# Will this change to a Trainium2 kernel pass its check?

The kernel runs 3 model parts in a row (switch, bloom560, glmedge) on the 8 cores of one Trainium2 chip. It is written with Tile and Bass and kept as a source tree under src/, which a build step joins into one file. The check builds it, runs it in the instruction-level simulator with the race detector on, and compares the outputs with a reference. The source before the change passes.

## The change

~~~diff
--- a/src/common/stream.py
+++ b/src/common/stream.py
@@ -1,8 +1,10 @@
 from dataclasses import dataclass
+from math import prod
 from typing import Callable
 from src.common.kinds import P
 from src.common.order import after
 RING = 4
+AHEAD = 3 * 2 ** 18
 @dataclass
 class Load:
     slot: str
@@ -22,11 +24,16 @@
         self.sems = [env.tc.alloc_semaphore(f"stream{i}") for i in range(RING)]
         self.small = []
     def group(self, tiles, dmas, behind=None, queue="sync"):
-        sem = self.sems[self.turn % RING]
-        self.turn += 1
-        with self.env.tc.tile_critical(name="loads", done={(sem, 16 * len(dmas)): tiles}) as section:
-            for dst, src in dmas:
-                getattr(self.env.nc, queue).dma_start(out=dst, in_=src).then_inc(sem, 16)
+        ahead = min(RING, len(dmas), max(2, AHEAD // max(2 * prod(src.shape) for _, src in dmas)))
+        sems = [self.sems[(self.turn + i) % RING] for i in range(ahead)]
+        self.turn += ahead
+        done = {(sem, 16 * len(dmas[i::ahead])): tiles for i, sem in enumerate(sems)}
+        engine = getattr(self.env.nc, queue)
+        with self.env.tc.tile_critical(name="loads", done=done) as section:
+            for i, (dst, src) in enumerate(dmas):
+                if i >= ahead:
+                    engine.wait_ge(sems[i % ahead], 16 * (i // ahead))
+                engine.dma_start(out=dst, in_=src).then_inc(sems[i % ahead], 16)
         if behind is not None:
             after(self.env, section, behind)
     def later(self, tile, dmas):
--- a/src/schedule.py
+++ b/src/schedule.py
@@ -111,7 +111,7 @@
     bl_inputs.spread_bias(env, b)
     bl_qkv.clear_queries(env, b)
     bl_qkv.also(env, b, lambda link: sw_combine.home(env, t, link))
-    keep_warm(env, 14)
+    keep_warm(env, 12)
     env.enter("bl.qkv")
     rest_of_v = bl_qkv.project(env, b)
     env.enter("bl.attn")
~~~

## Review

The change splits the loads of one group over several semaphores in src/common/stream.py and cuts keep_warm from 14 to 12 in src/schedule.py. What does the whole of src/common/stream.py do with its semaphores, turns, queues and waits, and which calls reach group?

~~~text
$ cat -n src/common/stream.py | sed -n '1,80p'
1	from dataclasses import dataclass
2	from typing import Callable
3	from src.common.kinds import P
4	from src.common.order import after
5	RING = 4
6	@dataclass
7	class Load:
8	    slot: str
9	    window: str
10	    source: Callable
11	    part: tuple = (0, None)
12	    base: int = 0
13	def matrix(name, tile=None):
14	    def source(env):
15	        w = env.ins[name]
16	        w = w[:, :] if tile is None else w[tile, :, :]
17	        return w.rearrange("(k p) c -> p k c", p=P)
18	    return source
19	class Stream:
20	    def __init__(self, env, loads):
21	        self.env, self.loads, self.tiles, self.turn = env, loads, {}, 0
22	        self.sems = [env.tc.alloc_semaphore(f"stream{i}") for i in range(RING)]
23	        self.small = []
24	    def group(self, tiles, dmas, behind=None, queue="sync"):
25	        sem = self.sems[self.turn % RING]
26	        self.turn += 1
27	        with self.env.tc.tile_critical(name="loads", done={(sem, 16 * len(dmas)): tiles}) as section:
28	            for dst, src in dmas:
29	                getattr(self.env.nc, queue).dma_start(out=dst, in_=src).then_inc(sem, 16)
30	        if behind is not None:
31	            after(self.env, section, behind)
32	    def later(self, tile, dmas):
33	        self.small.append((tile, dmas))
34	    def small_loads(self):
35	        dmas, sem = [dma for _, dmas in self.small for dma in dmas], self.env.tc.alloc_semaphore("small")
36	        with self.env.tc.tile_critical(name="small", done={(sem, 16 * len(dmas)): [tile for tile, _ in self.small]}):
37	            for dst, src in dmas:
38	                self.env.nc.gpsimd.dma_start(out=dst, in_=src).then_inc(sem, 16)
39	    def open(self, window, behind=None):
40	        for load in self.loads:
41	            if load.window == window:
42	                self.group([self.tile(load.slot)], self.dmas(load), behind)
43	    def tile(self, slot):
44	        if slot not in self.tiles:
45	            self.tiles[slot] = self.env.sb(slot)
46	        return self.tiles[slot]
47	    def dmas(self, load):
48	        src, dst, (first, last) = load.source(self.env), self.tile(load.slot), load.part
49	        return [(dst[:, k - load.base, :], src[:, k, :]) for k in range(first, last or src.shape[1])]
50	    def early(self, slot, window):
51	        for load in self.loads:
52	            if (load.slot, load.window) == (slot, window):
53	                for dst, src in self.dmas(load):
54	                    self.env.nc.sync.dma_start(out=dst, in_=src)
55	    def __getitem__(self, slot):
56	        return self.tiles[slot]
~~~

Lines 24 to 31 give the old group one semaphore per turn modulo RING of 4, with no wait inside the section; the changed section waits on its own semaphores. Callers outside the class were not shown. Which lines in src/ call group, open or early, use tile_critical or done, or name keep_warm?

~~~text
$ grep -rnE '\.group\(|\.open\(|\.early\(|tile_critical|keep_warm|Stream\(|Load\(|done=' src
src/bloom/norm.py:3:from src.common.linear import evacuate, keep_warm
src/bloom/norm.py:32:    keep_warm(env, 6, "wide")
src/bloom/inputs.py:6:    Load("bl_up", "experts, late", matrix("bloom560_w_up"), (0, 7)),
src/bloom/inputs.py:7:    Load("bl_up", "gather", matrix("bloom560_w_up"), (7, 8)),
src/bloom/inputs.py:8:    Load("bl_down", "bl.qkv", matrix("bloom560_w_down"), (0, 12)),
src/bloom/inputs.py:9:    Load("bl_down", "bl.hot", matrix("bloom560_w_down"), (12, 16)),
src/bloom/inputs.py:30:    env.w.group([tail] + [b["w" + n] for n in "qkv"], dmas)
src/bloom/inputs.py:33:    env.w.group([b["wo"][0]], [(b["wo"][0][:, n, :], rows(env.ins["bloom560_w_o"], env.half * (4 * P * D) + n * P * D, [[D, P], [1, D]]))
src/bloom/inputs.py:37:    env.w.group([b["rows"]], [(b["rows"][0:1, i, :], rows(env.ins[f"bloom560_b_{name}"], 0, [[D, 1], [1, D]]))
src/bloom/mlp.py:48:            env.w.open("bl.hot", made)
src/bloom/mlp.py:81:    env.w.open("gl.hidden", env.arrived(env.g["all"][:, 512:1024]))
src/bloom/project.py:6:from src.common.linear import keep_warm
src/bloom/project.py:32:    keep_warm(env, 6, "wide")
src/bloom/project.py:34:    keep_warm(env, 2, "wide")
src/bloom/qkv.py:20:    env.w.open("bl.qkv", env.note())
src/switch/inputs.py:6:    Load("sw_gate", "start", matrix("switch_w_gate", 0)),
src/switch/inputs.py:7:    Load("sw_up", "start", matrix("switch_w_up", 0)),
src/switch/inputs.py:8:    Load("sw_down", "start", matrix("switch_w_down", 0), (0, 4)),
src/switch/inputs.py:9:    Load("sw_down", "sw.proj", matrix("switch_w_down", 0), (4, 8)),
src/switch/inputs.py:10:    Load("sw_down", "experts", matrix("switch_w_down", 0), (8, 12)),
src/switch/inputs.py:23:        env.w.group([raw], [(raw[:], env.ins["switch_w_" + name][:, :].rearrange("(p k) c -> p k c", p=P))], behind)
src/switch/inputs.py:35:    env.w.group([mine], [dma for i in range(2) for dma in (
src/switch/inputs.py:38:    env.w.group([t["own"]], own_rows(env, "switch_x", D, t["own"]))
src/switch/inputs.py:44:    env.w.group([t["gates"], t["gown"], t["gm_row"]], [
src/switch/combine.py:17:        env.w.early("sw_down", "experts")
src/switch/qkv.py:3:from src.common.linear import accumulate, evacuate, keep_warm
src/switch/qkv.py:23:    keep_warm(env, 12, "half")
src/switch/qkv.py:31:    keep_warm(env, 2, "half")
src/switch/qkv.py:37:    keep_warm(env, 6, "half")
src/schedule.py:10:from src.common.linear import keep_warm, spread
src/schedule.py:58:    env.w.open("start")
src/schedule.py:78:    env.w.open("sw.proj", env.note())
src/schedule.py:79:    keep_warm(env, 3, "low")
src/schedule.py:83:    keep_warm(env, 6, "half")
src/schedule.py:86:    keep_warm(env, 18)
src/schedule.py:91:    env.w.open("experts", env.note())
src/schedule.py:94:    env.w.open("experts, late")
src/schedule.py:97:    env.w.open("gather", env.note())
src/schedule.py:114:    keep_warm(env, 14)
src/schedule.py:123:    env.w.open("bl.proj", env.note())
(53 lines in all)
~~~

The same reading of src/common/stream.py leaves open what the libraries do with the done mapping: whether counts are relative, when a semaphore is cleared, and who waits. Which lines in lib/concourse define tile_critical and handle done?

~~~text
$ grep -rnE 'tile_critical|\bdone\b' lib/concourse
(library or docs, not printed)
~~~

In src/ the callers of group include src/bloom/inputs.py and src/switch/inputs.py, but 53 lines matched and only 40 printed. The library search pointed to lib/concourse/tile_rust.pyi line 849, where done takes a mapping of semaphore and count to tiles. Are these counts relative to the section, must its semaphores start at zero, and when is one reset?

~~~text
$ cat -n lib/concourse/tile_rust.pyi | sed -n '845,924p'
(library or docs, not printed)
~~~

The stub lines show the done argument's type alone, so counts and resets stay unanswered: section-relative or cumulative, several keys per tile, a wait inside the body. Which pages and lines in docs/ explain done and tile_critical?

~~~text
$ grep -rnE 'done=|`done`|tile_critical' docs
(library or docs, not printed)
~~~

The search pointed to docs/trainium-docs/programming-models/02-tile.md lines 118 to 160: a listed tile counts as done once every key that lists it has its value, and values count from the entry to the section. How are raw waits inside a body, shared by sections and DMA queues, counted, and what must be true before a semaphore is shared?

~~~text
$ cat -n docs/trainium-docs/programming-models/02-tile.md | sed -n '116,172p'
(library or docs, not printed)
~~~

02-tile.md lines 147 and 157 showed that values count from the entry, that the count at entry of a listed semaphore is added to the body's own wait_ge, and that an increment made by this core waits for the previous section on its semaphore; line 161 has a body refused at the build when its increments are countable and do not come to the largest listed value. Which shapes, queues and lists reach group from both inputs files, and what do after and rows do?

~~~text
$ grep -rnE '\.group\(|dmas|queue=|def (after|rows|own_rows|arrived|note|sb|keep_warm)|add_manual_dep|nc\.sync\.|local_sem|wait_ge|done=' src
src/bloom/inputs.py:25:    tail, dmas = b["tail"], []
src/bloom/inputs.py:28:        dmas += folded_from(env, "bloom560_w_" + name, P, w[:].rearrange("p k c -> p (k c)"),
src/bloom/inputs.py:30:    env.w.group([tail] + [b["w" + n] for n in "qkv"], dmas)
src/bloom/inputs.py:33:    env.w.group([b["wo"][0]], [(b["wo"][0][:, n, :], rows(env.ins["bloom560_w_o"], env.half * (4 * P * D) + n * P * D, [[D, P], [1, D]]))
src/bloom/inputs.py:37:    env.w.group([b["rows"]], [(b["rows"][0:1, i, :], rows(env.ins[f"bloom560_b_{name}"], 0, [[D, 1], [1, D]]))
src/bloom/qkv.py:31:    def rows(self, name, part, n):
src/switch/inputs.py:19:        env.nc.sync.dma_start(out=x[:], in_=rows(env.ins["switch_x"], env.half * (P * D) + 2 * i * P * D, [[D, P], [1, D]]))
src/switch/inputs.py:23:        env.w.group([raw], [(raw[:], env.ins["switch_w_" + name][:, :].rearrange("(p k) c -> p k c", p=P))], behind)
src/switch/inputs.py:28:        load = env.nc.sync.dma_start(out=table[0:64, :], in_=rows(bias, at, [[1, 64], [1, width + 64]]))
src/switch/inputs.py:35:    env.w.group([mine], [dma for i in range(2) for dma in (
src/switch/inputs.py:38:    env.w.group([t["own"]], own_rows(env, "switch_x", D, t["own"]))
src/switch/inputs.py:39:def own_rows(env, name, width, tile):
src/switch/inputs.py:44:    env.w.group([t["gates"], t["gown"], t["gm_row"]], [
src/common/arena.py:49:    def sbuf(self, name):
src/common/pipe.py:33:                self.engine(engine).wait_ge(*mark)
src/common/pipe.py:40:                env.nc.tensor.wait_ge(env.pipe_sem(("step", place, engine, self.set)), before + i + 1)
src/common/pipe.py:46:        with self.env.tc.tile_critical(name=self.name, done=done):
src/common/pipe.py:65:                    self.env.nc.tensor.wait_ge(*ends[i - len(self.banks)])
src/common/stream.py:24:    def group(self, tiles, dmas, behind=None, queue="sync"):
src/common/stream.py:27:        with self.env.tc.tile_critical(name="loads", done={(sem, 16 * len(dmas)): tiles}) as section:
src/common/stream.py:28:            for dst, src in dmas:
src/common/stream.py:32:    def later(self, tile, dmas):
src/common/stream.py:33:        self.small.append((tile, dmas))
src/common/stream.py:35:        dmas, sem = [dma for _, dmas in self.small for dma in dmas], self.env.tc.alloc_semaphore("small")
src/common/stream.py:36:        with self.env.tc.tile_critical(name="small", done={(sem, 16 * len(dmas)): [tile for tile, _ in self.small]}):
src/common/stream.py:37:            for dst, src in dmas:
src/common/stream.py:42:                self.group([self.tile(load.slot)], self.dmas(load), behind)
src/common/stream.py:47:    def dmas(self, load):
src/common/stream.py:53:                for dst, src in self.dmas(load):
src/common/stream.py:54:                    self.env.nc.sync.dma_start(out=dst, in_=src)
src/common/kinds.py:14:def rows(tensor, offset, pattern):
src/common/order.py:4:def rows_of(tokens, parity):
src/common/order.py:7:def after(env, late, early, sync=True, why="order by hand"):
src/common/order.py:10:    env.tc.add_manual_dep(late, early.ins.name, mybir.DependencyInfo(kind, mybir.DependencyReason.DATA), reason=why)
src/common/vectors.py:12:        tile, row, dmas = self.env.sb(rows_slot), 0, []
src/common/vectors.py:14:            dmas.append((tile[row:row + k, :], self.env.ins[name][:].rearrange("(k p) -> k p", p=P)))
src/common/vectors.py:16:        self.env.w.later(tile, dmas)
src/common/env.py:29:    def arrived(self, tile):
src/common/env.py:32:    def note(self):
src/common/env.py:35:    def sb(self, name):
(47 lines in all)
~~~

The search showed callers in src/bloom/inputs.py lines 30, 33, 37 and src/switch/inputs.py lines 23, 35, 38, 44; no printed group call passes queue. Shapes and what after does were not shown beyond add_manual_dep in order.py line 10. What does src/bloom/inputs.py put in dmas, in shape, in count and in overlap of destinations?

~~~text
$ cat -n src/bloom/inputs.py | sed -n '1,60p'
1	from src.bloom.config import D, KQ, MASKED, NEW, SPAN, TAIL
2	from src.common.kinds import ALU, F32, P, rows
3	from src.common.linear import accumulate, spread
4	from src.common.stream import Load, matrix
5	BL_LOADS = [
6	    Load("bl_up", "experts, late", matrix("bloom560_w_up"), (0, 7)),
7	    Load("bl_up", "gather", matrix("bloom560_w_up"), (7, 8)),
8	    Load("bl_down", "bl.qkv", matrix("bloom560_w_down"), (0, 12)),
9	    Load("bl_down", "bl.hot", matrix("bloom560_w_down"), (12, 16)),
10	]
11	def clear_folded(env, b):
12	    for key, slot in (("tail", "bl_tail"), ("ga", "bl_ga"), ("ba", "bl_ba")):
13	        b[key] = env.sb(slot)
14	        env.nc.gpsimd.memset(b[key][:], 0.0)
15	def folded_from(env, name, width, first, second):
16	    src, run, left = env.ins[name], KQ * width, (D - NEW - TAIL * KQ) * width
17	    return [(first, rows(src, 0, [[run, P], [1, run]])),
18	            (second[0:TAIL, 0:run], rows(src, NEW * width, [[run, TAIL], [1, run]])),
19	            (second[TAIL:TAIL + 1, 0:left], rows(src, NEW * width + TAIL * run, [[run, 1], [1, left]]))]
20	def load_norm(env, b):
21	    for name in ("ga", "ba"):
22	        v = b[name]
23	        env.w.later(v, folded_from(env, f"bloom560_{name[0]}_a", 1, v[:, 0, :], v[:, 1, :]))
24	def load_folded(env, b):
25	    tail, dmas = b["tail"], []
26	    for i, name in enumerate("qkv"):
27	        w = b["w" + name] = env.sb("bl_w" + name)
28	        dmas += folded_from(env, "bloom560_w_" + name, P, w[:].rearrange("p k c -> p (k c)"),
29	                            tail[:, i, :, :].rearrange("p k c -> p (k c)"))
30	    env.w.group([tail] + [b["w" + n] for n in "qkv"], dmas)
31	def load_wo(env, b):
32	    b["wo"] = [env.sb(f"bl_wo{who}") for who in range(2)]
33	    env.w.group([b["wo"][0]], [(b["wo"][0][:, n, :], rows(env.ins["bloom560_w_o"], env.half * (4 * P * D) + n * P * D, [[D, P], [1, D]]))
34	                               for n in range(4)])
35	def load_rows(env, b):
36	    b["rows"] = env.sb("bl_rows")
37	    env.w.group([b["rows"]], [(b["rows"][0:1, i, :], rows(env.ins[f"bloom560_b_{name}"], 0, [[D, 1], [1, D]]))
38	                              for i, name in enumerate(("o", "down"))])
39	def spread_bias(env, b):
40	    b["bdown"] = env.sb("bl_bdown")
41	    spread(env, b["bdown"], b["rows"][0:1, 1, :], ("act", "dve"))
42	def fold_bias(env, b):
43	    nc = env.nc
44	    ps = env.ps("low", [P, 4], F32)
45	    for i, name in enumerate("qkv"):
46	        parts = (b["w" + name][:], b["tail"][:, i, :, :])
47	        accumulate(env, ps[:, i:i + 1], (
48	            (w[:, k, :], b["ba"][:, j, k:k + 1]) for j, w in enumerate(parts) for k in range(KQ)))
49	        bias = b["b_" + name] = env.sb("bl_b" + name)
50	        nc.vector.tensor_tensor(out=bias[:], in0=ps[:, i:i + 1], in1=env.vec["bloom560_b_" + name], op=ALU.add)
51	    nc.vector.tensor_scalar(out=b["b_q"][:], in0=b["b_q"][:], scalar1=0.125, scalar2=None, op0=ALU.mult)
52	def fold_weights(env, b):
53	    nc, gain = env.nc, env.sb("bl_ga32")
54	    nc.vector.tensor_copy(out=gain[:], in_=b["ga"][:])
55	    for i, name in enumerate("qkv"):
56	        w, tail = b["w" + name], env.sb("bl_fold")
57	        for k in range(KQ):
58	            nc.scalar.mul(out=tail[:, k, :], in_=b["tail"][:, i, k, :], mul=gain[:, 1, k:k + 1])
59	            nc.vector.scalar_tensor_tensor(out=w[:, k, :], in0=w[:, k, :], scalar=gain[:, 0, k:k + 1], in1=tail[:, k, :],
60	                                           op0=ALU.mult, op1=ALU.add)
~~~

Lines 15 to 41 show nine separate destinations in load_folded, differing in tile, in rows or in the slice i of tail, all tiles listed together, and four and two in load_wo and load_rows, each count at least two. The type rows returns stays open. In src/schedule.py, which work stands around each load window, and what follows keep_warm at line 114?

~~~text
$ cat -n src/schedule.py | sed -n '48,127p'
48	    sw_inputs.load_weights(env, t, "v", sent)
49	    sw_inputs.load_tables(env, t, sent)
50	    sw_qkv.gained_weights(env, t, "qk", env.nc.vector)
51	    busiest = sw_route.Busiest(env, t)
52	    busiest.masks()
53	    t["gm"] = env.sb("sw_gm")
54	    spread(env, t["gm"], t["gm_row"], ("act", "act"))
55	    sw_inputs.spread_table(env, t["bias_a"], BIAS_A)
56	    sw_inputs.load_own(env, t, sw_qkv.first_half(env, t))
57	    late = env.vec.load(LATE, "v_late_rows")
58	    env.w.open("start")
59	    env.consts.rest()
60	    sw_attend.prepare(env, t)
61	    sw_qkv.gained_weights(env, t, "v", env.nc.gpsimd)
62	    bl_inputs.clear_folded(env, b)
63	    bl_inputs.load_norm(env, b)
64	    env.enter("sw.qkv")
65	    rest_of_q = sw_qkv.second_half(env, t, (busiest.by_core, lambda: sw_inputs.spread_table(env, t["bias_b"], BIAS_B)))
66	    bl_inputs.load_slope(env, b)
67	    env.w.small_loads()
68	    env.consts.orders()
69	    sw_inputs.share_wo(env, t)
70	    env.enter("sw.attn")
71	    t["v"] = env.sb("sw_v")
72	    v = sw_qkv.values(env, t)
73	    sw_attend.attend(env, t, [lambda: (rest_of_q(), v[0]()), *v[1:]])
74	    sw_attend.swap(env, t)
75	    env.enter("sw.proj")
76	    sw_inputs.share_b(env, t)
77	    busiest.rounds()
78	    env.w.open("sw.proj", env.note())
79	    keep_warm(env, 3, "low")
80	    sw_route.load_most(env, t)
81	    sw_route.setup(env, t)
82	    sw_project.add_own(env, t)
83	    keep_warm(env, 6, "half")
84	    sw_project.project_out(env, t)
85	    sw_combine.first_tokens(env, t)
86	    keep_warm(env, 18)
87	    sw_project.scale(env, t)
88	    sw_combine.scale_gates(env, t)
89	    bl_inputs.load_rows(env, b)
90	    sw_combine.more_rounds(env, t)
91	    env.w.open("experts", env.note())
92	    bl_inputs.load_folded(env, b)
93	    bl_inputs.load_wo(env, b)
94	    env.w.open("experts, late")
95	    sw_combine.first_round(env, t, lambda: (sw_project.split(env, t), bl_inputs.alibi(env, b)))
96	    env.enter("sw.combine")
97	    env.w.open("gather", env.note())
98	    bl_qkv.open_share(env, t, b)
99	    sw_combine.turn_gates(env, t)
100	    env.vec.turn(LATE, late, "v_late")
101	    row = b["first_stats"] = bl_norm.FirstStats(env)
102	    sw_combine.output(env, t, row)
103	def bloom(env):
104	    t, b = env.t, env.b
105	    row = b["first_stats"]
106	    env.enter("bl.norm")
107	    bl_norm.first_norm(env, t, b, row)
108	    bl_qkv.share(env, b)
109	    bl_inputs.fold_bias(env, b)
110	    bl_inputs.fold_weights(env, b)
111	    bl_inputs.spread_bias(env, b)
112	    bl_qkv.clear_queries(env, b)
113	    bl_qkv.also(env, b, lambda link: sw_combine.home(env, t, link))
114	    keep_warm(env, 14)
115	    env.enter("bl.qkv")
116	    rest_of_v = bl_qkv.project(env, b)
117	    env.enter("bl.attn")
118	    bl_attend.open_swap(env, b)
119	    bl_output.clear(env, env.g)
120	    bl_attend.attend(env, b, rest_of_v)
121	    bl_attend.swap(env, b)
122	    env.enter("bl.proj")
123	    env.w.open("bl.proj", env.note())
124	    bl_project.open_link(env, b, env.g)
125	    bl_project.add_residual(env, t, b)
126	    keep_warm(env, 5, "wide")
127	    bl_project.project_out(env, b)
~~~

Lines 57 to 98 of src/schedule.py show start, sw.proj, experts, "experts, late" and gather opened amid switch work and bloom loads; what lies behind keep_warm at line 114 is bl_qkv.project, and its own body is not shown. In src/switch/inputs.py, do the groups at lines 23, 35, 38 and 44 hold overlapping destinations, lists below two, or sources whose shape is not plain?

~~~text
$ cat -n src/switch/inputs.py | sed -n '1,60p'
1	from src.common.kinds import P, rows
2	from src.common.order import PLACES, after
3	from src.common.stream import Load, matrix
4	from src.switch.config import BIAS_A, BIAS_B, D, EXPERTS, ROW, TILES
5	SW_LOADS = [
6	    Load("sw_gate", "start", matrix("switch_w_gate", 0)),
7	    Load("sw_up", "start", matrix("switch_w_up", 0)),
8	    Load("sw_down", "start", matrix("switch_w_down", 0), (0, 4)),
9	    Load("sw_down", "sw.proj", matrix("switch_w_down", 0), (4, 8)),
10	    Load("sw_down", "experts", matrix("switch_w_down", 0), (8, 12)),
11	]
12	def load_gain(env, t):
13	    t["g_a"] = env.sb("sw_ga")
14	    with env.nc.allow_non_contiguous_dma("a gain, six numbers a partition"):
15	        env.nc.scalar.dma_start(out=t["g_a"][:], in_=env.ins["switch_g_a"][:].rearrange("(p k) -> p k", p=P))
16	def load_tokens(env, t):
17	    t["x"] = [env.sb("sw_x") for _ in range(TILES // 2)]
18	    for i, x in enumerate(t["x"]):
19	        env.nc.sync.dma_start(out=x[:], in_=rows(env.ins["switch_x"], env.half * (P * D) + 2 * i * P * D, [[D, P], [1, D]]))
20	def load_weights(env, t, names, behind=None):
21	    for name in names:
22	        raw = t["raw_" + name] = env.sb("sw_raw_w")
23	        env.w.group([raw], [(raw[:], env.ins["switch_w_" + name][:, :].rearrange("(p k) c -> p k c", p=P))], behind)
24	def load_tables(env, t, behind):
25	    t["bias_a"], t["bias_b"] = env.sb("sw_bias_a"), env.sb("sw_bias_b")
26	    bias = env.ins["switch_pos_bias"]
27	    for table, at, width in ((t["bias_a"], env.half * ROW, BIAS_A), (t["bias_b"], 2 * ROW + 512 - env.half * 512, BIAS_B)):
28	        load = env.nc.sync.dma_start(out=table[0:64, :], in_=rows(bias, at, [[1, 64], [1, width + 64]]))
29	        after(env, load, behind)
30	def spread_table(env, table, width):
31	    env.nc.scalar.copy(out=table[64:P, 0:width], in_=table[0:64, 64:64 + width])
32	def load_own(env, t, behind):
33	    ins, t["own"] = env.ins, env.sb("sw_own")
34	    head, pair, w_o, mine = 64 * D, 3 * 64 * D, ins["switch_w_o"], t["wo"][0]
35	    env.w.group([mine], [dma for i in range(2) for dma in (
36	        (mine[:, 1, i, :], rows(w_o, env.half * (2 * pair) + i * pair + head, [[D, P], [1, D]])),
37	        (mine[0:64, 0, i, :], rows(w_o, env.half * (2 * pair) + i * pair, [[D, 64], [1, D]])))], behind)
38	    env.w.group([t["own"]], own_rows(env, "switch_x", D, t["own"]))
39	def own_rows(env, name, width, tile):
40	    return [(tile[part, :], rows(env.ins[name], env.pid * (P * width) + parity * width, [[2 * width, P // 2], [1, width]]))
41	            for parity, part in PLACES]
42	def load_gates(env, t):
43	    t["gates"], t["gown"], t["gm_row"] = (env.sb("sw_" + n) for n in ("gates", "gown", "gm_row"))
44	    env.w.group([t["gates"], t["gown"], t["gm_row"]], [
45	        (t["gates"][:], env.ins["switch_gates"][:, :].rearrange("(p n) e -> p n e", p=P)),
46	        *own_rows(env, "switch_gates", EXPERTS, t["gown"]), (t["gm_row"][:], rows(env.ins["switch_g_m"], 0, [[D, 1], [1, D]]))])
47	def share_wo(env, t):
48	    mine, theirs = t["wo"]
49	    t["swap"].run(*(t["swap"].to_peer(*(wo[parts, h, :, :].rearrange("p i d -> p (i d)") for wo in (theirs, mine)))
50	                    for h, parts in ((1, slice(0, P)), (0, slice(0, 64)))))
51	def share_b(env, t):
52	    for wo in t["wo"]:
53	        env.nc.scalar.copy(out=wo[64:P, 0, :, :], in_=wo[64:P, 1, :, :])
~~~

Lines 23 to 46 show groups of one, four, two and four transfers with separate destinations, so none is empty or depends on order inside its group. Still open: what rows returns, whether another holder of the stream semaphores exists, and whether keep_warm's count feeds anything. Which src/ lines decide these?

~~~text
$ grep -rnE '\.sems\b|self\.turn\b|RING|stream\{|AP\(|kind = |def keep_warm|range\(n\)|range\(count\)|warm\"|def note|def arrived|def rows\(|Switch\(|\.If\(|alloc_semaphore|wait_critical|ge\(\*' src
src/bloom/qkv.py:31:    def rows(self, name, part, n):
src/bloom/qkv.py:32:        for k in range(*PARTS[part]):
src/bloom/qkv.py:39:            for k in range(*PARTS[part]):
src/switch/experts.py:19:RING = ["mid", "low", "mid", "low"]
src/switch/experts.py:30:            return nc.scalar.activation(out=acts[i % len(RING)][:], in_=bank[:, 0:COLS], func=ACT.Relu)
src/switch/experts.py:33:                    for x in (acts[i % len(RING)][:], bank[:, COLS:2 * COLS]))
src/switch/experts.py:52:    acts = [env.sb("sw_act") for _ in RING]
src/switch/experts.py:54:        run_plain(env, RING, hidden_jobs(env, t, inp, acts) + result_jobs(env, t, None))
src/switch/experts.py:57:        pipe = Pipe(env, "experts", RING, tiles)
src/switch/attend.py:3:from src.common.exchange import RING, Link
src/switch/attend.py:8:    t["swap"] = Link(env, [t["mix_in"][:], *(tile[:, :, :, :] for tile in (*t["ht"], t["wo"][1]))], RING)
src/switch/combine.py:16:    with env.tc.If(t["most_here"] > SLOTS):
src/common/transpose.py:4:    for k in range(n):
src/common/transpose.py:10:    for k in range(n):
src/common/pipe.py:33:                self.engine(engine).wait_ge(*mark)
src/common/pipe.py:65:                    self.env.nc.tensor.wait_ge(*ends[i - len(self.banks)])
src/common/stream.py:5:RING = 4
src/common/stream.py:21:        self.env, self.loads, self.tiles, self.turn = env, loads, {}, 0
src/common/stream.py:22:        self.sems = [env.tc.alloc_semaphore(f"stream{i}") for i in range(RING)]
src/common/stream.py:25:        sem = self.sems[self.turn % RING]
src/common/stream.py:26:        self.turn += 1
src/common/stream.py:35:        dmas, sem = [dma for _, dmas in self.small for dma in dmas], self.env.tc.alloc_semaphore("small")
src/common/kinds.py:14:def rows(tensor, offset, pattern):
src/common/kinds.py:15:    return bass.AP(tensor[tuple(slice(None) for _ in tensor.shape)].tensor, offset, pattern)
src/common/order.py:9:    kind = mybir.DependencyClass.Sync if sync else mybir.DependencyClass.NoSync
src/common/consts.py:15:        self.warm = env.sb("c_warm")
src/common/plan.py:10:    Slot("c_warm", (512,), "sw.norm", "gl.out"),
src/common/env.py:24:            self.pipe_sems[key] = self.tc.alloc_semaphore("_".join(str(x) for x in key))
src/common/env.py:29:    def arrived(self, tile):
src/common/env.py:32:    def note(self):
src/common/linear.py:7:def keep_warm(env, turns, bank="mid"):
src/common/exchange.py:4:RING = 16
src/common/exchange.py:11:        self.sems = list(self.cc.sems)
src/common/exchange.py:12:        self.own, self.sent = self.sems.pop() if own else None, [0] * ARMS
src/common/exchange.py:16:        taken, self.sems = self.sems[:count], self.sems[count:]
~~~

kinds.py line 15 builds a bass.AP from the pattern, and the stream semaphores appear in stream.py alone among the matches; keep_warm's body was not shown. experts.py line 57 uses Pipe, whose body is itself a section. Do the open calls in src/bloom/mlp.py, lines 48 and 81, sit inside another section's body or arm?

~~~text
$ cat -n src/bloom/mlp.py | sed -n '26,85p'
26	    bank = env.ps("wide", [P, 1024], F32)[:, 0:part.stop - part.start]
27	    accumulate(env, bank, ((b["hid"][:, f, cols], env.w["bl_down"][:, f, part]) for f in range(KF)))
28	    def use():
29	        own, theirs = sides(odd)
30	        env.nc.scalar.copy(out=b["theirs"][theirs, part], in_=bank[theirs, :])
31	        env.nc.vector.tensor_tensor(out=b["x2"][own, part], in0=bank[own, :], in1=b["x2"][own, part], op=ALU.add)
32	    return use
33	def swap(b, odd, part):
34	    own, theirs = sides(odd)
35	    return b["link"].to_peer(b["from"][own, part], b["theirs"][theirs, part])
36	def finish(env, b, odd, part):
37	    own, _ = sides(odd)
38	    return env.nc.vector.tensor_tensor(out=b["y1"][own, part], in0=b["x2"][own, part], in1=b["from"][own, part], op=ALU.add)
39	def odd_tokens(env, b):
40	    b["hid"], b["theirs"], b["y1"], b["turn"] = env.sb("bl_hid"), env.sb("bl_theirs"), env.sb("bl_y1"), 0
41	    tiles = iter(range(2 * KH))
42	    def folds(f, at):
43	        if f in at:
44	            fold(env, next(tiles), at[f])
45	    for f in range(AHEAD):
46	        made = up(env, b, f, of(b, 0), lambda h: h[:, 0::3, :])
47	        if f == 2:
48	            env.w.open("bl.hot", made)
49	        folds(f, {2: "dve"})
50	    for f in range(AHEAD):
51	        up(env, b, f, of(b, 1), lambda h: h[:, 1:3, :])
52	        folds(f, {0: "dve", 3: "act", 5: "dve"})
53	    for f in range(AHEAD, KF):
54	        up(env, b, f, of_both(b, True), lambda h: h[:, 0:2, :])
55	        folds(f, {8: "dve", 11: "dve", 14: "act"})
56	    rest = [("act", "act", "act"), ("act", "act")]
57	    for n in range(2):
58	        use = sums(env, b, True, COLS[n])
59	        for i, on in enumerate(rest[n]):
60	            fold(env, next(tiles), on)
61	            if n and i == 0:
62	                finish(env, b, True, COLS[0])
63	        use()
64	        if n == 0:
65	            b["link"].run(swap(b, True, COLS[0]))
66	    b["link"].run(swap(b, True, COLS[1]), odd_half(env, b, 0))
67	    b["last_folds"] = [*tiles]
68	def odd_half(env, b, n):
69	    part = COLS[n]
70	    return b["link"].to_all(env.g["all"][:, part], b["y1"][0:HALF, part], [0, 1])
71	def even_tokens(env, b):
72	    for f in range(AHEAD, KF):
73	        up(env, b, f, of_both(b, False), lambda h: h[:, 2:4, :][:, ::-1, :])
74	        if f == AHEAD:
75	            finish(env, b, True, COLS[1])
76	        if (f - AHEAD) % 2 and b["last_folds"]:
77	            fold(env, b["last_folds"].pop(0), "act" if (f - AHEAD) % 4 == 3 else "dve")
78	    assert not b["last_folds"]
79	    env.nc.scalar.preload_act_table_set(EXP_LN)
80	    b["link"].run(odd_half(env, b, 1))
81	    env.w.open("gl.hidden", env.arrived(env.g["all"][:, 512:1024]))
82	    return sums(env, b, False, COLS[0])
~~~

The printed lines of src/bloom/mlp.py place the open call at line 48 in a plain traced loop and the one at line 81 in even_tokens after its loop, with no section or arm opened there; callers of those functions were not printed. Line 45 also uses a name AHEAD, which the change introduces in stream.py; RING already stands with different values in stream.py, experts.py and exchange.py, so joining likely keeps module names apart. Does the changed kernel pass the check?

## Verdict

1. The change spreads a group's transfers over up to four stream semaphores and makes the issuing engine wait before reusing one; keep_warm at schedule.py line 114 gets 12 instead of 14.
2. Before, stream.py lines 25 to 29 issued every transfer without a body wait, and one total finished all tiles.
3. Data race: every key now lists every tile. 02-tile.md line 147 requires all keys to be reached, so readers still wait for the whole group. The printed inputs files give separate destinations inside each group.
4. Semaphore race: before transfer i, the wait is 16 * (i // ahead), the full total of the earlier transfers on that semaphore in this section. Line 157 adds the count at entry to that wait, and an increment made by this core waits for what the previous section adds to the semaphore. Sixteen times each slice length is what the body adds to that semaphore, as line 168 asks.
5. Deadlock weighs most: the sync queue now stalls inside a group. The awaited transfers were issued earlier on that queue, and the printed group calls pass no other queue. Nothing later on it is needed for them to land. The placement of the exchange instructions and the body of order.after were not read in full, so this stays partly open.
6. Refusal: kinds.py line 15 builds an AP with a plain pattern; its shape property was not read. AHEAD also exists in mlp.py, as RING does in three files, so a collision is unlikely.
7. keep_warm's body was not read; a smaller count likely affects timing alone. The likely result is a pass.

Forecast: passes.

## The check

~~~text
tile_stack_switch_bloom560_glmedge.py: 43 modules, 1912 lines
Relative error of output 0 in the simulator: 4.004e-03
Relative error of output 1 in the simulator: 6.717e-03
Relative error of output 2 in the simulator: 7.653e-03
1 passed
~~~

## What the pass rests on

The changed kernel passed, with three relative errors under eight thousandths; the pass does not show which line it rests on. The candidate is the done mapping that lists all tiles under every key. Does the race detector in lib/concourse judge by established order or by simulated time, and where does it raise RaceCondition?

~~~text
$ grep -rnE 'RaceCondition|SemaphoreRace|happens.before|vector clock' lib/concourse
(library or docs, not printed)
~~~

The search pointed to lib/concourse/race_detector.pyi, with RaceCondition and its subclass SemaphoreRace at lines 41 and 42 and a statement about transfers near line 141; it did not show order against time. Does the stub there say what orders a DMA write before a read on another engine?

~~~text
$ cat -n lib/concourse/race_detector.pyi | sed -n '84,160p'
(library or docs, not printed)
~~~

In the stub lines, order against time was not stated outright. Does a run with tiles listed under the first key alone, other semaphores listed empty, lose the order between later transfers and their readers?

Each key of done lists all tiles of the group, so a reader waits until every semaphore of the group has reached its total. That list guards the transfers that signal the second, third or fourth semaphore. With the tiles under the first key alone, Tile should wait only for transfers 0, ahead, 2 * ahead and so on. Transfers on the other semaphores, likely gm_row as the fourth in load_gates among them, then have no wait before their readers, and the race detector should report a read of SBUF against an unfinished transfer.

~~~diff
--- a/src/common/stream.py
+++ b/src/common/stream.py
@@ -27,7 +27,7 @@
         ahead = min(RING, len(dmas), max(2, AHEAD // max(2 * prod(src.shape) for _, src in dmas)))
         sems = [self.sems[(self.turn + i) % RING] for i in range(ahead)]
         self.turn += ahead
-        done = {(sem, 16 * len(dmas[i::ahead])): tiles for i, sem in enumerate(sems)}
+        done = {(sem, 16 * len(dmas[i::ahead])): tiles if i == 0 else [] for i, sem in enumerate(sems)}
         engine = getattr(self.env.nc, queue)
         with self.env.tc.tile_critical(name="loads", done=done) as section:
             for i, (dst, src) in enumerate(dmas):
~~~

The build likely succeeds and the run fails with a data race: RaceCondition between a sync-queue load's write into a group's tile and an engine's read of it, likely among the early switch tiles.

~~~text
tile_stack_switch_bloom560_glmedge.py: 43 modules, 1912 lines
E   concourse.bass_interp.WorkerRaceCondition: Worker process crashed during simulation: 1 (exit code 1), 2 (exit code 1), 3 (exit code 1), 4 (exit code 1), 5 (exit code 1), 6 (exit code 1), 7 (exit code 1), 8 (exit code 1)
E   Worker 1 raised bass_rust.RaceCondition: Single-core race (core 0)
E   READ(sw_gm_row_20_152) without proper synchronization with prior op WRITE(sw_gm_row_20_152) that updates stream1 to 32, but this READ only waited on stream1 >= 16. The prior op is SDMA packets on HWDGE queue of SP (qSPDynamicHW) engines 0 (#9 on engine 0).
E   Prior Instruction I-158 :  SP DMACopy wait:S[stream1]>=16 out=[dt.bfloat16@sw_gm_row_20_152_set:[[768, 1], [1, 768]]] in=[dt.bfloat16@switch_g_m_set:[[768, 1], [1, 768]]] queue=qSPDynamicHW mode=Copy oob_is_err=True cce_op=AluOpType.bypass single_packet=False ant_dge_precooked=True  update:S[stream1]+=16 layer=timed_kernel
E   Current Instruction I-785 :  PE Matmult wait:S[stream2]>=16 out=[dt.float32@low_51_784_set:[[512, 128], [1, 384]]] in=[dt.bfloat16@sw_gm_row_20_152_set:[[768, 1], [1, 384]], dt.bfloat16@c_ones_11_130_set:[[128, 1], [1, 128]]] start_tensor_calc=True stop_tensor_calc=True tile_size=(32, 128) tile_position=(0, 0) ldweights=False  update:S[PE_88]++1 layer=timed_kernel
E   Prior WRITE AP: PhysicalAccessPattern(ap=[[768, 1], [1, 768]], offset=0, dtype=dt.bfloat16, dynamic_ap_info=None, memref='sw_gm_row_20_152', memsetref='sw_gm_row_20_152_set', shape_register=None, bass_ap=None)
E   Current READ AP: PhysicalAccessPattern(ap=[[768, 1], [1, 384]], offset=0, dtype=dt.bfloat16, dynamic_ap_info=None, memref='sw_gm_row_20_152', memsetref='sw_gm_row_20_152_set', shape_register=None, bass_ap=None)
E   Shadow view of prior WRITE:30
E   Shadow view of current READ:96
E   Prior Instruction Traceback:
E     File "test_sim_stack_switch_bloom560_glmedge.py", line 1161, in test_tile_stack_switch_bloom560_glmedge
E       _rtest()
E     File "test_sim_stack_switch_bloom560_glmedge.py", line 867, in test_tile_stack_switch_bloom560_glmedge
E       _ret = tile_stack_switch_bloom560_glmedge_kernel(tc, ins, outs)
E     File "src/main.py:15, in tile_stack_switch_bloom560_glmedge_kernel
E       schedule__run(tc, ins, outs)
E     File "src/schedule.py:33, in schedule__run
E       schedule__switch(env)
E     File "src/schedule.py:46, in schedule__switch
E       switch_inputs__load_gates(env, t)
E     File "src/switch/inputs.py:44, in switch_inputs__load_gates
E       env.w.group([t["gates"], t["gown"], t["gm_row"]], [
E     File "src/common/stream.py:36, in group
E       engine.dma_start(out=dst, in_=src).then_inc(sems[i % ahead], 16)
E   Current Instruction Traceback:
E     File "test_sim_stack_switch_bloom560_glmedge.py", line 1161, in test_tile_stack_switch_bloom560_glmedge
E       _rtest()
E     File "test_sim_stack_switch_bloom560_glmedge.py", line 867, in test_tile_stack_switch_bloom560_glmedge
E       _ret = tile_stack_switch_bloom560_glmedge_kernel(tc, ins, outs)
E     File "src/main.py:15, in tile_stack_switch_bloom560_glmedge_kernel
E       schedule__run(tc, ins, outs)
E     File "src/schedule.py:33, in schedule__run
E       schedule__switch(env)
E     File "src/schedule.py:54, in schedule__switch
E       common_linear__spread(env, t["gm"], t["gm_row"], ("act", "act"))
E     File "src/common/linear.py:25, in common_linear__spread
E       common_linear__accumulate(env, ps[:], [(env.consts.ones[0:1, :], row[:, part])])
E     File "src/common/linear.py:4, in common_linear__accumulate
E       mms = [env.nc.tensor.matmul(out, lhsT=lhsT, rhs=rhs, start=i == 0, stop=i == len(pairs) - 1)
E   caused by RuntimeError: in instruction I-785: OpDebugInfo(OpDebugInfoData { op_name: None, tensorizer_id: None, filename: Some("tile_stack_switch_bloom560_glmedge.py"), lineno: Some(342), bass_funcname: Some("common_linear__accumulate"), kernel_name: Some("test_tile_stack_switch_bloom560_glmedge:timed_kernel"), 
E   (The other workers' errors are in this exception's `raised`, and on stderr.)
1 failed
~~~

## Why

In src/common/stream.py the changed group spreads its transfers over several stream semaphores and lists every tile under each key of done. By 02-tile.md, a tile of a done= section that stands under several keys is finished once all of them are reached. The second run bears this out: with the tiles under the first key alone, the race detector raised RaceCondition on sw_gm_row. The SP transfer into it raises stream1 to 32, while the PE matmul that reads it waited for stream2 at 16 and was covered on stream1 only to 16. The runs do not isolate the wait_ge inside the section or the smaller keep_warm count.

In these runs, the read of sw_gm_row held where the tile was listed under a count that included its own transfer, and raced where it was listed only under another transfer's semaphore.

Read before the verdict: src/common/stream.py:1-80, lib/concourse/tile_rust.pyi:845-924, docs/trainium-docs/programming-models/02-tile.md:116-172, src/bloom/inputs.py:1-60, src/schedule.py:48-127, src/switch/inputs.py:1-60, src/bloom/mlp.py:26-85.
